# Will this change to a Trainium2 kernel pass its check?

The kernel runs 3 model parts in a row (internlm, longf, tinymoe) on the 8 cores of one Trainium2 chip. It is written with Tile and Bass and kept as a source tree under src/, which a build step joins into one file. The check builds it, runs it in the instruction-level simulator with the race detector on, and compares the outputs with a reference. The source before the change passes.

## The change

~~~diff
--- a/src/internlm/loads.py
+++ b/src/internlm/loads.py
@@ -17,11 +17,11 @@
     yield x[0]
     yield from projection_loads(k, plan, 0, (1, 2))
     yield x[1]
+    yield from projection_loads(k, plan, 1, (1, 2))
     yield from angle_loads(k, plan, 0)
-    yield from projection_loads(k, plan, 1, (1, 2))
+    yield x[2]
     yield from projection_loads(k, plan, 0, (0,))
     yield from projection_loads(k, plan, 1, (0,))
-    yield x[2]
     yield from angle_loads(k, plan, 1)
     yield from x[3:]
 def output_loads(k, plan, core):
--- a/src/internlm/plan.py
+++ b/src/internlm/plan.py
@@ -7,12 +7,11 @@
         a = k.arena
         tiles = range(TILES)
         self.x = [a.sbuf("x", [P, WIDTH], BF16, C + 4096 * i, "load-attn1") for i in tiles]
-        size, at, self.w = STEPS // CHUNKS, C + 20_480, []
-        for c in range(CHUNKS):
-            self.w.append([])
-            for name, width in WEIGHTS:
-                self.w[c].append(a.sbuf(name, [P, size, width], BF16, at, "load-attn1"))
-                at += size * width * 2
+        s, self.w = k.area(C + 20_480, C + 36_864), [[None] * len(WEIGHTS) for _ in range(CHUNKS)]
+        for w in (1, 2, 0):
+            for c in range(CHUNKS):
+                name, width = WEIGHTS[w]
+                self.w[c][w] = s.take(name, [P, STEPS // CHUNKS, width], BF16, "load-attn1" if w else "load-attn2")
         self.xT = Ring(a, "xT", [P, STEPS, P], BF16, A, 2, "attn1")
         s = k.area(GATHERED, D + 36_864)
         self.near_parts = {i: s.take("near_parts", [P, READ], BF16, "load-attn2") for i in tiles if i}
@@ -22,7 +21,7 @@
         self.y_near = {i: s.take("y_near", [P, READ], BF16, "load-attn2") for i in tiles if i}
         self.y_rows = {i: s.take("y_rows", [ROWS, READ], BF16, "attn1-ffn2") for i in tiles if i}
         self.x_rows = s.take("x_rows", [OWN, WIDTH], BF16, "load-crit2")
-        self.first_xT = a.sbuf("first_xT", [P, STEPS, P], BF16, s.at, "attn1")
+        self.first_xT = a.sbuf("first_xT", [P, STEPS, P], BF16, s.at, "attn1-attn2")
         self.y_far = s.take("y_far", [OWN, FAR], BF16, "crit2-moe")
         self.y_first = s.take("y_first", [ROWS, READ], BF16, "crit2-moe")
         self.far = k.nc.dram_tensor("far", [CORES, OWN, FAR], BF16)
--- a/src/score.py
+++ b/src/score.py
@@ -20,6 +20,8 @@
 flip_query = step("flip_query")
 weigh = step("weigh")
 flip_weights = step("flip_weights")
+begin_weights = step("begin_weights")
+end_weights = step("end_weights")
 mix = step("mix")
 near_part = step("near_part")
 near_sum = step("near_sum")
@@ -67,23 +69,24 @@
 load_lower = step("load_lower")
 INTERNLM = (
     spread_gain(), wake(20), scale(0), flip(0), stats(0), load_w_o(), load_biases(), load_rows(), load_lift(1),
-    kv(0, 0), scale(1), flip(1), stats(1), scale(2), kv(0, 1), turn_key(), load_heads(), late_consts(),
-    kv(1, 0), flip(2), kv(1, 1), flip_key(), q(1, 0), stats(2), q(1, 1), scale(3), turn(1), stats(3),
-    kv(2, 0), flip(3), kv(2, 1), flip_heads(1), q(2, 0), weigh(1), q(2, 1), scale(4), turn(2),
-    kv(3, 0), flip_weights(1), kv(3, 1), flip_heads(2), mix(1), q(3, 0), weigh(2), near_part(1), q(3, 1), turn(3), stats(4),
-    flip(4), flip_weights(2), kv(4, 0), flip_heads(3), mix(2), weigh(3), kv(4, 1), near_part(2), near_sum(1), q(4, 0), q(4, 1),
-    flip_weights(3), turn(4), mix(3), q(0, 0), near_part(3), q(0, 1), mark(1), load_lift(0, after=1), load_lower(0),
+    kv(0, 0), scale(1), flip(1), stats(1), kv(0, 1), turn_key(), scale(2), load_heads(),
+    kv(1, 0), kv(1, 1), flip_key(), flip(2), stats(2), q(1, 0), q(1, 1), scale(3), turn(1),
+    kv(2, 0), flip(3), stats(3), kv(2, 1), flip_heads(1), q(2, 0), weigh(1), q(2, 1), scale(4), turn(2), late_consts(),
+    kv(3, 0), flip_weights(1), kv(3, 1), flip_heads(2), mix(1), q(3, 0), weigh(2), q(3, 1), turn(3), near_part(1), stats(4),
+    flip(4), flip_weights(2), kv(4, 0), flip_heads(3), mix(2), weigh(3), kv(4, 1), near_part(2), q(4, 0), q(4, 1),
+    flip_weights(3), turn(4), mix(3), flip_heads(4), near_part(3),
 )
 CROSSING = (
-    turn_query(), near_sum(2), near_consts(), flip_heads(4), flip_query(), weigh(4), flip2(0), project2(0), near_sum(3), flip_heads2(0),
-    flip_weights(4), weigh(0), flip2(1), mix(4), project2(1), near_part(4), flip_heads2(1), flip2(2), project2(2), flip_heads2(2),
+    near_sum(1), near_sum(2), near_sum(3), mark_sent(1), load_lift(0, 0, after=1), near_consts(), flip2(0), project2(0), flip2(1),
+    flip_heads2(0), project2(1), flip_heads2(1), begin_weights(4), flip2(2), project2(2), end_weights(4), flip_heads2(2),
 )
 LONGF = (
-    near_attend(0), near(0), near_attend(1), flip_weights(0), far_part(1), near_attend(2), near_attend(3), mix(0),
-    flip_rows(), weigh2(0), near_sum(4),
-    near(1), far_part(2), near(2), near(3), near(4), near(5), near(6),
-    far_part(3), weigh2(1), flip2(3), project2(3), load_small(),
-    near(7), mark_sent(3), load_lift(2, after=3), flip_heads2(3), far_part(4), far_part(0), load_own(), widen_gain(),
+    near_attend(0), near(0), near_attend(1), flip_weights(4), near_attend(2), mix(4), near_attend(3), mark_sent(2),
+    load_lift(0, 1, after=2), load_lower(0),
+    near_part(4), q(0, 0), q(0, 1), turn_query(), flip_rows(), flip_query(), far_part(1), weigh(0),
+    near(1), near(2), far_part(2), near_sum(4), near(3), near(4), near(5), near(6),
+    flip_weights(0), mix(0), far_part(3), flip2(3), project2(3), load_small(),
+    near(7), mark_sent(3), load_lift(2, after=3), flip_heads2(3), far_part(4), far_part(0), weigh2(0), weigh2(1), load_own(), widen_gain(),
 )
 TINYMOE = (
     flip3(), far_sum(), links(), flip_weights2(0), mix2(0), weigh2(2), flip_weights2(1), lift(0, 0), mix2(1), lift(0, 1),
~~~

## Review

The diff adds the steps begin_weights and end_weights, and stretches first_xT to attn2 while splitting w's lifetimes. Which definitions and uses of these names, and of flip_weights, mark and mark_sent, does src/ hold?

~~~text
$ grep -rnE 'begin_weights|end_weights|flip_weights\b|first_xT|mark_sent|def mark|def step|load_lift|load_lower|near_sum|attn2' src
src/tinymoe/plan.py:7:    (A, "proj1-moe", A + 2 * MATRIX, "attn2-moe"),
src/tinymoe/plan.py:36:        self.gain_raw = s.take("gain3", [P, STEPS // 2, 2], BF16, "attn2-moe2")
src/tinymoe/plan.py:37:        self.gain = s.take("gain3_wide", [P, STEPS // 2, 2], F32, "attn2-moe2")
src/tinymoe/plan.py:38:        self.gates = s.take("gates", [TOKENS, EXPERTS], BF16, "attn2-moe2")
src/tinymoe/pipeline.py:10:    def step(self, k, plan, x, before, sums):
src/score.py:6:def step(name):
src/score.py:22:flip_weights = step("flip_weights")
src/score.py:25:near_sum = step("near_sum")
src/score.py:48:mark_sent = step("mark_sent")
src/score.py:66:load_lift = step("load_lift")
src/score.py:67:load_lower = step("load_lower")
src/score.py:69:    spread_gain(), wake(20), scale(0), flip(0), stats(0), load_w_o(), load_biases(), load_rows(), load_lift(1),
src/score.py:73:    kv(3, 0), flip_weights(1), kv(3, 1), flip_heads(2), mix(1), q(3, 0), weigh(2), near_part(1), q(3, 1), turn(3), stats(4),
src/score.py:74:    flip(4), flip_weights(2), kv(4, 0), flip_heads(3), mix(2), weigh(3), kv(4, 1), near_part(2), near_sum(1), q(4, 0), q(4, 1),
src/score.py:75:    flip_weights(3), turn(4), mix(3), q(0, 0), near_part(3), q(0, 1), mark(1), load_lift(0, after=1), load_lower(0),
src/score.py:78:    turn_query(), near_sum(2), near_consts(), flip_heads(4), flip_query(), weigh(4), flip2(0), project2(0), near_sum(3), flip_heads2(0),
src/score.py:79:    flip_weights(4), weigh(0), flip2(1), mix(4), project2(1), near_part(4), flip_heads2(1), flip2(2), project2(2), flip_heads2(2),
src/score.py:82:    near_attend(0), near(0), near_attend(1), flip_weights(0), far_part(1), near_attend(2), near_attend(3), mix(0),
src/score.py:83:    flip_rows(), weigh2(0), near_sum(4),
src/score.py:86:    near(7), mark_sent(3), load_lift(2, after=3), flip_heads2(3), far_part(4), far_part(0), load_own(), widen_gain(),
src/score.py:91:    weigh2(3), mix2(2), lift(0, 2), lift(0, 3), flip_weights2(3), mix2(3), own(0), load_lower(1), load_lift(3),
src/score.py:92:    load_lower(2), lift(1, 0), scales(), send_far(), lift(1, 1), lift(1, 2), factors(), gate(0), lift(1, 3), gate(1),
src/score.py:93:    spread_norm(0), spread_norm(1), lower(0), lift(2, 0), lift(2, 1), own(1), lift(2, 2), lift(2, 3), own(2), mark_sent(6),
src/score.py:94:    load_lift(4, after=6), load_lower(3), load_lower(4), gate(2), lower(1), expert(3), own_lift(0), own_lift(1), own_lift(2),
src/schedule.py:74:            "begin_weights": lambda i: attention1.begin_weights(k, p, i),
src/schedule.py:75:            "end_weights": lambda i: attention1.end_weights(k, p, i),
src/schedule.py:76:            "flip_weights": lambda i: attention1.flip_weights(k, p, i),
src/schedule.py:79:            "near_sum": lambda i: output1.near_sum(k, self.link, p, i),
src/schedule.py:106:            lambda: attention2.flip_weights(k, p, group),
src/schedule.py:121:            "mark_sent": lambda n: k.marks.pass_by(k.nc.gpsimd, n),
src/schedule.py:138:            "flip_weights2": lambda j: attention2.flip_weights(k, p, tile(j)),
src/schedule.py:155:        def step(x):
src/schedule.py:173:            "load_lift": lambda x, *which: self.load(loads3.lift_loads(k, p, x, which or (0, 1))),
src/schedule.py:174:            "load_lower": lambda x: self.load(loads3.lower_loads(k, p, x)),
src/internlm/tokens.py:21:    xT = plan.flipped[i] = plan.xT.take() if i else plan.first_xT
src/internlm/output.py:24:def near_sum(k, link, plan, i):
src/internlm/plan.py:18:        self.near_parts = {i: s.take("near_parts", [P, READ], BF16, "load-attn2") for i in tiles if i}
src/internlm/plan.py:22:        self.y_near = {i: s.take("y_near", [P, READ], BF16, "load-attn2") for i in tiles if i}
src/internlm/plan.py:25:        self.first_xT = a.sbuf("first_xT", [P, STEPS, P], BF16, s.at, "attn1")
src/internlm/plan.py:30:        self.near_part = Ring(a, "near_part", [P, READ], BF16, B + 33_792, 2, "attn1-attn2")
(65 lines in all)
~~~

The grep showed begin_weights and end_weights wired at schedule.py:74-75, mark_sent as a pass_by on gpsimd at 121, and load_lift with an optional pair at 173. How do these steps, load and the stages around them run?

~~~text
$ cat -n src/schedule.py | sed -n '20,99p'
20	from src.tinymoe import experts as experts3
21	from src.tinymoe import loads as loads3
22	from src.tinymoe import output as output3
23	from src.tinymoe import tokens as tokens3
24	from src.tinymoe.pipeline import Pipeline
25	from src.tinymoe.plan import Plan as Plan3
26	LATER_SENDS = 8
27	class Schedule:
28	    def __init__(self, k):
29	        self.k = k
30	        self.one, self.two, self.three = Plan1(k), Plan2(k), Plan3(k)
31	        self.links = ExitStack()
32	        self.link = self.mark = None
33	        self.steps = self.internlm() | self.longf() | self.tinymoe()
34	    def connect(self, outs, sends, stream=None, spare=0):
35	        self.links.close()
36	        self.link = self.links.enter_context(exchange(self.k.tc, outs, sends, stream, spare))
37	    def play(self, steps):
38	        for step in steps:
39	            self.mark = step.after
40	            self.steps[step.name](*step.numbers)
41	    def load(self, loads):
42	        self.k.stream.load(loads, self.mark)
43	    def begin(self):
44	        self.load(loads1.first_loads(self.k, self.one))
45	        self.core, self.pool_core = self.k.nc.sync.partition_id(), self.k.nc.gpsimd.partition_id()
46	        one, two = self.one, self.two
47	        arrivals = (*one.near_parts.values(), *one.y_near.values(), *one.far_parts, two.near_mix_all, two.near_parts, two.near_out_rows)
48	        self.connect([t[:] for t in arrivals], len(arrivals), spare=LATER_SENDS)
49	    def internlm(self):
50	        k, p = self.k, self.one
51	        def kv(i, c):
52	            if c == 0:
53	                qkv1.open_bank(k, p, i)
54	            qkv1.project(k, p, i, c, (1, 2), c == 0, (i, c) == (0, 1))
55	        def q(i, c):
56	            if (i, c) == (0, 0):
57	                qkv1.open_bank(k, p, i)
58	            qkv1.project(k, p, i, c, (0,), (i, c) == (0, 0), c == 1)
59	        return {
60	            "load_w_o": lambda: self.load(loads1.output_loads(k, p, self.core)),
61	            "stats": lambda i: tokens1.statistics(k, p, i),
62	            "flip": lambda i: tokens1.flip_tokens(k, p, i),
63	            "spread_gain": lambda: tokens1.spread_gain(k, p),
64	            "scale": lambda i: tokens1.scale_tokens(k, p, i),
65	            "kv": kv,
66	            "q": q,
67	            "turn": lambda i: qkv1.turn_heads(k, p, i),
68	            "turn_key": lambda: qkv1.turn_heads(k, p, 0, qkv1.KEY),
69	            "turn_query": lambda: qkv1.turn_heads(k, p, 0, qkv1.QUERY),
70	            "flip_key": lambda: qkv1.flip_heads(k, p, 0, qkv1.KEY),
71	            "flip_query": lambda: qkv1.flip_heads(k, p, 0, qkv1.QUERY),
72	            "flip_heads": lambda i: qkv1.flip_heads(k, p, i),
73	            "weigh": lambda i: attention1.weigh(k, p, i),
74	            "begin_weights": lambda i: attention1.begin_weights(k, p, i),
75	            "end_weights": lambda i: attention1.end_weights(k, p, i),
76	            "flip_weights": lambda i: attention1.flip_weights(k, p, i),
77	            "mix": lambda i: attention1.mix_values(k, p, i),
78	            "near_part": lambda i: output1.near_part(k, self.link, p, i),
79	            "near_sum": lambda i: output1.near_sum(k, self.link, p, i),
80	            "far_part": lambda i: output1.far_part(k, self.link, p, i),
81	            "far_sum": lambda: output1.far_sum(k, p),
82	            "send_far": lambda: output1.send_far(self.link, p),
83	            "store_near": lambda *tiles: output1.store_near(k, p, tiles),
84	            "store_far": lambda: output1.store_far(k, self.link, p),
85	        }
86	    def longf(self):
87	        k, p = self.k, self.two
88	        def last_links():
89	            arrivals = (p.mix_all, p.midT_all, *p.parts, self.three.parts, self.three.y_all)
90	            self.connect([*(t[:] for t in arrivals), self.one.far[:, :, :], self.one.first[:, :, :]], 8, "last")
91	        group = attention2.near_group()
92	        tile = attention2.tile_group
93	        near_steps = (
94	            lambda: near.begin_projection(k, p, self.one),
95	            lambda: near.end_projection(k, p),
96	            lambda: near.norm_mid(k, p),
97	            lambda: near.flip_mid(k, p),
98	            lambda: near.lift(k, p),
99	            lambda: near.begin_lower(k, p),
~~~

The same grep lines point to the later half of schedule.py, where the marks and load_lift and load_lower stand. How do load_lift and load_lower queue their transfers, and what do mark and mark_sent do?

~~~text
$ cat -n src/schedule.py | sed -n '100,179p'
100	            lambda: near.lower(k, self.link, p),
101	            lambda: near.sum_parts(k, self.link, p),
102	        )
103	        near_attention = (
104	            lambda: attention2.score_heads(k, p, group),
105	            lambda: attention2.soften(k, p, group),
106	            lambda: attention2.flip_weights(k, p, group),
107	            lambda: (attention2.mix_values(k, p, group, p.near_mix[:]), attention2.gather_near(self.link, p)),
108	        )
109	        own_steps = (
110	            lambda: attention2.scatter_own(self.link, p),
111	            lambda: own.project(k, p),
112	            lambda: own.gather_mid(k, self.link, p),
113	            lambda: own.scatter_parts(self.link, p, 0),
114	            lambda: own.scatter_parts(self.link, p, 1),
115	            lambda: own.add(k, p),
116	            lambda: own.finish(k, p),
117	            lambda: own.send(self.link, p),
118	        )
119	        return {
120	            "mark": lambda n: k.marks.pass_by(k.nc.tensor, n),
121	            "mark_sent": lambda n: k.marks.pass_by(k.nc.gpsimd, n),
122	            "hold_sends": lambda n: k.marks.hold_sends(n),
123	            "late_consts": lambda: k.consts.late(),
124	            "wake": lambda n: keep_warm(k.nc, k.flips.take("warm", [P, P], F32)[:], k.consts.ident[:], n),
125	            "warm": lambda n, bank=0: keep_warm(k.nc, k.arena.psum("warm", [P, 512], F32, bank)[:], p.w_o[:, 0, 0:512], 2 * n),
126	            "near_consts": lambda: near.constants(k, p),
127	            "flip_rows": lambda: params2.flip_rows(k, p),
128	            "spread_norm": lambda n: own.spread_norm(k, p, n),
129	            "flip2": lambda j: tokens2.flip_tokens(k, p, self.one, j),
130	            "project2": lambda j: qkv2.project(k, p, j),
131	            "flip_heads2": lambda j: qkv2.flip_heads(k, p, j),
132	            "links": last_links,
133	            "load_heads": lambda: self.load(loads2.head_loads(k, p, self.pool_core)),
134	            "load_biases": lambda: self.load(loads2.bias_loads(k, p, self.core)),
135	            "load_rows": lambda: self.load(loads2.row_loads(k, p)),
136	            "load_own": lambda: loads2.load_own_rows(k, p, self.one),
137	            "weigh2": lambda j: attention2.weigh(k, p, tile(j)),
138	            "flip_weights2": lambda j: attention2.flip_weights(k, p, tile(j)),
139	            "mix2": lambda j: attention2.mix_values(k, p, tile(j), attention2.owned(p, j)),
140	            "near_attend": lambda n: near_attention[n](),
141	            "near": lambda n: near_steps[n](),
142	            "own": lambda n: own_steps[n](),
143	            "own_lift": lambda f: own.lift(k, p, f),
144	            "own_lower": lambda s: own.lower(k, p, s),
145	        }
146	    def tinymoe(self):
147	        k, p = self.k, self.three
148	        sums, hidden = {}, {}
149	        def lift(x, *quarters):
150	            for quarter in quarters or range(4):
151	                experts3.lift(k, p, x, quarter, sums.setdefault(x, []))
152	        def gate(x):
153	            hidden[x] = experts3.gate(k, p, x, sums[x])
154	        pipeline = Pipeline(k.tc)
155	        def step(x):
156	            hidden[x] = pipeline.step(k, p, x, hidden[x - 1], self.sums)
157	        def lower(x):
158	            if x == 0:
159	                self.sums = experts3.output_banks(k)
160	            experts3.lower(k, p, x, hidden[x], self.sums)
161	        last_steps = (
162	            lambda: (output3.partial(k, p, self.sums), output3.scatter(self.link, p)),
163	            lambda: output3.finish(k, self.link, p),
164	            lambda: self.link.collect(
165	                [self.two.landed, p.landed],
166	                lambda: (own.store_output(k, self.two), output3.store(k, p)),
167	                ENGINE.SP,
168	                ENGINE.Activation,
169	            ),
170	        )
171	        return {
172	            "load_small": lambda: self.load(loads3.small_loads(k, p)),
173	            "load_lift": lambda x, *which: self.load(loads3.lift_loads(k, p, x, which or (0, 1))),
174	            "load_lower": lambda x: self.load(loads3.lower_loads(k, p, x)),
175	            "widen_gain": lambda: k.nc.scalar.copy(p.gain[:], p.gain_raw[:]),
176	            "flip3": lambda: tokens3.flip_tokens(k, p, self.two),
177	            "scales": lambda: tokens3.scales(k, p),
178	            "factors": lambda: tokens3.factors(k, p),
179	            "lift": lift,
~~~

schedule.py:120 passes mark on tensor and 121 passes mark_sent on gpsimd, so the diff's mark_sent(1) in place of mark(1) changes the engine; 173 hands its further numbers to lift_loads. Hazards to close: what is kept between begin_weights(4) and flip_weights(4), the w and first_xT lifetimes, and the mark numbers. What do begin_weights and end_weights hold, as named at schedule.py:74-75?

~~~text
$ cat -n src/internlm/attention.py | sed -n '1,70p'
1	from src.common.evac import copy
2	from src.common.pe import chain, flip
3	from src.common.softmax import exponents, normalize
4	from src.common.types import BF16, F32, P
5	from src.internlm.config import HEAD, QUERIES, SCALE, TILES
6	BANK_TILES = 4
7	def score(k, plan, i, g):
8	    ring = k.pairs if i < BANK_TILES else k.wide
9	    out = ring.take("score", [P, i + 1, P], F32)
10	    query, keys = plan.qkT[:, i, g, :], plan.qkT[:, :, QUERIES, :]
11	    for first in range(0, i + 1, BANK_TILES):
12	        last = min(first + BANK_TILES, i + 1)
13	        k.nc.tensor.matmul(out[:, first:last, :], lhsT=query, rhs=keys[:, first:last, :], start=True, stop=last <= i)
14	    chain(k.nc, out[:, i, :], [(k.consts.ident[:], k.consts.upto[:])], start=False)
15	    return out
16	def begin_weights(k, plan, i):
17	    scores = [score(k, plan, i, g)[:].rearrange("t j r -> t (j r)") for g in range(QUERIES)]
18	    tiles = plan.weighted[i] = [plan.weights.take() for _ in range(QUERIES)]
19	    flat = [t[:].rearrange("t j r -> t (j r)")[:, : (i + 1) * P] for t in tiles]
20	    plan.scored[i] = flat, plan.small.take()[:]
21	    exponents(k.nc, flat, scores, SCALE, plan.scored[i][1])
22	def end_weights(k, plan, i):
23	    normalize(k.nc, *plan.scored[i])
24	def weigh(k, plan, i):
25	    begin_weights(k, plan, i)
26	    end_weights(k, plan, i)
27	def flip_weights(k, plan, i):
28	    count = i + 1
29	    turned = plan.weightsT.take()
30	    for g, engine in enumerate(("dve", "act")):
31	        bank = k.turns.take("turn", [P, count, P], BF16)
32	        flip(k.nc, bank, [plan.weighted[i][g][:, j, :] for j in range(count)], k.consts.ident)
33	        copy(k.nc, engine, turned[:, :count, g, :], bank[:])
34	    plan.weighted[i] = turned
35	def mix_values(k, plan, i):
36	    out = k.mixes.take("mix", [HEAD, QUERIES, P], F32)
37	    chain(k.nc, out[:], [(plan.v[:, j, :], plan.weighted[i][:, j]) for j in range(i + 1)])
38	    plan.mixed[i] = plan.mix.take()
39	    copy(k.nc, "act", plan.mixed[i][:], out[:])
~~~

Lines 16-26 split weigh into exponents and normalize, and score at line 8 takes k.wide for tile 4; the rings of weights and small are made elsewhere. Where does plan.py, named in the diff, place them, w, first_xT and everything near them?

~~~text
$ cat -n src/internlm/plan.py | sed -n '1,75p'
1	from src.common.arena import A, B, C, D, Ring
2	from src.common.memory import GATHERED, WORK, WORK_END, X_OWN, Y_ALL
3	from src.common.types import BF16, CORES, F32, P
4	from src.internlm.config import ANGLE_PARTS, CHUNKS, FAR, HEAD, OWN, QUERIES, READ, ROWS, STEPS, TILES, TURNED, WEIGHTS, WIDTH
5	class Plan:
6	    def __init__(self, k):
7	        a = k.arena
8	        tiles = range(TILES)
9	        self.x = [a.sbuf("x", [P, WIDTH], BF16, C + 4096 * i, "load-attn1") for i in tiles]
10	        size, at, self.w = STEPS // CHUNKS, C + 20_480, []
11	        for c in range(CHUNKS):
12	            self.w.append([])
13	            for name, width in WEIGHTS:
14	                self.w[c].append(a.sbuf(name, [P, size, width], BF16, at, "load-attn1"))
15	                at += size * width * 2
16	        self.xT = Ring(a, "xT", [P, STEPS, P], BF16, A, 2, "attn1")
17	        s = k.area(GATHERED, D + 36_864)
18	        self.near_parts = {i: s.take("near_parts", [P, READ], BF16, "load-attn2") for i in tiles if i}
19	        self.far_parts = [s.take("far_parts", [P, FAR if i else WIDTH], BF16, "load-crit2") for i in tiles]
20	        self.w_o = s.take("w_o", [P, QUERIES, WIDTH], BF16, "load-crit2")
21	        s = k.area(Y_ALL, Y_ALL + 20_480)
22	        self.y_near = {i: s.take("y_near", [P, READ], BF16, "load-attn2") for i in tiles if i}
23	        self.y_rows = {i: s.take("y_rows", [ROWS, READ], BF16, "attn1-ffn2") for i in tiles if i}
24	        self.x_rows = s.take("x_rows", [OWN, WIDTH], BF16, "load-crit2")
25	        self.first_xT = a.sbuf("first_xT", [P, STEPS, P], BF16, s.at, "attn1")
26	        self.y_far = s.take("y_far", [OWN, FAR], BF16, "crit2-moe")
27	        self.y_first = s.take("y_first", [ROWS, READ], BF16, "crit2-moe")
28	        self.far = k.nc.dram_tensor("far", [CORES, OWN, FAR], BF16)
29	        self.first = k.nc.dram_tensor("first", [CORES, ROWS, READ], BF16)
30	        self.near_part = Ring(a, "near_part", [P, READ], BF16, B + 33_792, 2, "attn1-attn2")
31	        self.far_part = Ring(a, "far_part", [P, WIDTH], BF16, B + 25_600, 2, "proj1-attn2")
32	        self.junk = Ring(a, "junk", [P, WIDTH], BF16, A + 24_576, 1, "load-attn1")
33	        self.xg = Ring(a, "xg", [P, WIDTH], BF16, A + 28_672, 2, "load-attn1")
34	        self.gain = a.sbuf("gain", [P, WIDTH], BF16, B + 25_600, "load-attn1")
35	        self.gain_row = a.sbuf("gain_row", [1, WIDTH], BF16, B + 29_696, "load")
36	        s = k.area(WORK, WORK_END)
37	        self.angles = [
38	            [s.take(name, [P, len(part), HEAD // 2], BF16, "load-attn1") for name in ("cos", "sin")] for part in ANGLE_PARTS
39	        ]
40	        self.root = s.take("root", [P, TILES], F32, "load-attn1")
41	        self.mean_square = s.take("mean_square", [P, TILES], F32, "load-attn1")
42	        self.raw = s.ring("raw", [P, TURNED, HEAD], BF16, 1, "attn1")
43	        self.qk = s.ring("qk", [P, TURNED, HEAD], BF16, 1, "attn1")
44	        self.part = s.ring("part", [P, 2, TURNED, HEAD], BF16, 1, "attn1")
45	        self.qkT = s.take("qkT", [P, TILES, TURNED, P], BF16, "attn1")
46	        self.v = s.take("v", [P, TILES, HEAD], BF16, "attn1")
47	        self.weights = s.ring("weights", [P, TILES, P], BF16, 2, "attn1")
48	        self.weightsT = s.ring("weightsT", [P, TILES, QUERIES, P], BF16, 1, "attn1")
49	        self.small = s.ring("small", [P, 4, QUERIES], F32, 4, "attn1")
50	        self.mix = k.area(X_OWN, Y_ALL).ring("mix", [P, QUERIES, P], BF16, TILES, "attn1-attn2")
51	        self.scaled, self.flipped, self.projected, self.heads, self.scored, self.weighted, self.mixed = {}, {}, {}, {}, {}, {}, {}
52	    def angles_of(self, i):
53	        part = next(n for n, tiles in enumerate(ANGLE_PARTS) if i in tiles)
54	        return [t[:, i - ANGLE_PARTS[part][0], :] for t in self.angles[part]]
~~~

The diff sets lifetimes by names such as load-attn2. Which tiles claim which region and life in src/?

~~~text
$ grep -rnE '"[a-z0-9]+-(attn|crit|moe|ffn|near|proj|gate|end|load|out)[a-z0-9]*"|"attn1"|"attn2"|PHASES|phases|GATHERED|^    *[A-D], |MATRIX\b|^[A-D],|^[A-D] =|LIVES|Ring\(.*"(crit|attn|proj)' src
src/tinymoe/plan.py:2:from src.common.memory import GATHERED, WORK, WORK_END
src/tinymoe/plan.py:5:MATRIX = 12_288
src/tinymoe/plan.py:7:    (A, "proj1-moe", A + 2 * MATRIX, "attn2-moe"),
src/tinymoe/plan.py:8:    (B, "load-moe", B + 2 * MATRIX, "crit2-moe"),
src/tinymoe/plan.py:9:    (C + MATRIX, "ffn2-moe", C, "moe"),
src/tinymoe/plan.py:10:    (A, "moe2", A + 2 * MATRIX, "moe2"),
src/tinymoe/plan.py:11:    (B, "moe2", B + 2 * MATRIX, "moe2"),
src/tinymoe/plan.py:19:            self.up.append(a.sbuf("up", [P, STEPS, HIDDEN], BF16, lift + MATRIX, lift_life))
src/tinymoe/plan.py:22:        self.gated = s.ring("gated", [P, HIDDEN_STEPS, TOKENS], F32, 2, "moe-moe2")
src/tinymoe/plan.py:23:        self.lifted = s.ring("lifted", [P, HIDDEN_STEPS, TOKENS], F32, 2, "moe-moe2")
src/tinymoe/plan.py:24:        self.hT = s.take("hT", [P, STEPS, TOKENS], BF16, "moe-moe2")
src/tinymoe/plan.py:25:        self.root = s.take("root3", [P, TOKENS], F32, "moe-moe2")
src/tinymoe/plan.py:26:        self.factor = s.take("factor", [P, EXPERTS, TOKENS], F32, "moe-moe2")
src/tinymoe/plan.py:28:        d = k.area(D + 3520, GATHERED)
src/tinymoe/plan.py:33:        self.yT = d.take("yT", [P, source, TOKENS], BF16, "moe-moe2")
src/tinymoe/plan.py:35:        self.hidden = k.area(D, D + 1536).ring("hidden3", [P, HIDDEN_STEPS, TOKENS], BF16, 2, "moe-moe2")
src/tinymoe/plan.py:36:        self.gain_raw = s.take("gain3", [P, STEPS // 2, 2], BF16, "attn2-moe2")
src/tinymoe/plan.py:37:        self.gain = s.take("gain3_wide", [P, STEPS // 2, 2], F32, "attn2-moe2")
src/tinymoe/plan.py:38:        self.gates = s.take("gates", [TOKENS, EXPERTS], BF16, "attn2-moe2")
src/tinymoe/plan.py:39:        s = k.area(GATHERED, GATHERED + 10_240)
src/tinymoe/plan.py:40:        self.parts = s.take("parts3", [TOKENS, CORES, COLUMNS], BF16, "ffn2-out")
src/tinymoe/plan.py:41:        self.y_all = s.take("y3_all", [TOKENS, CORES, COLUMNS], BF16, "ffn2-out")
src/tinymoe/plan.py:42:        self.total = s.take("total3", [TOKENS, COLUMNS], BF16, "ffn2-out")
src/tinymoe/plan.py:43:        self.part = a.sbuf("part3", [TOKENS, WIDTH], BF16, C, "moe2-out")
src/internlm/plan.py:2:from src.common.memory import GATHERED, WORK, WORK_END, X_OWN, Y_ALL
src/internlm/plan.py:9:        self.x = [a.sbuf("x", [P, WIDTH], BF16, C + 4096 * i, "load-attn1") for i in tiles]
src/internlm/plan.py:14:                self.w[c].append(a.sbuf(name, [P, size, width], BF16, at, "load-attn1"))
src/internlm/plan.py:16:        self.xT = Ring(a, "xT", [P, STEPS, P], BF16, A, 2, "attn1")
src/internlm/plan.py:17:        s = k.area(GATHERED, D + 36_864)
src/internlm/plan.py:18:        self.near_parts = {i: s.take("near_parts", [P, READ], BF16, "load-attn2") for i in tiles if i}
src/internlm/plan.py:19:        self.far_parts = [s.take("far_parts", [P, FAR if i else WIDTH], BF16, "load-crit2") for i in tiles]
src/internlm/plan.py:20:        self.w_o = s.take("w_o", [P, QUERIES, WIDTH], BF16, "load-crit2")
src/internlm/plan.py:22:        self.y_near = {i: s.take("y_near", [P, READ], BF16, "load-attn2") for i in tiles if i}
src/internlm/plan.py:23:        self.y_rows = {i: s.take("y_rows", [ROWS, READ], BF16, "attn1-ffn2") for i in tiles if i}
src/internlm/plan.py:24:        self.x_rows = s.take("x_rows", [OWN, WIDTH], BF16, "load-crit2")
src/internlm/plan.py:25:        self.first_xT = a.sbuf("first_xT", [P, STEPS, P], BF16, s.at, "attn1")
src/internlm/plan.py:26:        self.y_far = s.take("y_far", [OWN, FAR], BF16, "crit2-moe")
src/internlm/plan.py:27:        self.y_first = s.take("y_first", [ROWS, READ], BF16, "crit2-moe")
src/internlm/plan.py:30:        self.near_part = Ring(a, "near_part", [P, READ], BF16, B + 33_792, 2, "attn1-attn2")
src/internlm/plan.py:31:        self.far_part = Ring(a, "far_part", [P, WIDTH], BF16, B + 25_600, 2, "proj1-attn2")
(95 lines in all)
~~~

plan.py line 25 gives first_xT life attn1 before the change, line 10 starts w at C plus 20480, and lines 42-49 end the attention tiles at attn1. The phase order was not shown. What does arena.py, imported at plan.py line 1, define?

~~~text
$ grep -rnE '^.+$' src/common/arena.py
1:from math import prod
2:from src.common.types import BYTES
3:SLOT = 36_864
4:A, B, C, D = (n * SLOT for n in range(4))
5:SMALL = 4 * SLOT
6:END = 212_800
7:BANK = 2048
8:PHASES = ("load", "attn1", "proj1", "attn2", "crit2", "ffn2", "moe", "moe2", "out")
9:def size_of(shape, dtype):
10:    return -(-prod(shape[1:]) * BYTES[dtype] // 32) * 32
11:class Arena:
12:    def __init__(self, tc, stack):
13:        self.pool = stack.enter_context(tc.sbuf_pool(name="arena", bufs=1))
14:        self.banks = stack.enter_context(tc.psum_pool(name="banks", bufs=1))
15:        self.spots = []
16:        self.count = 0
17:    def fresh(self, name):
18:        self.count += 1
19:        return f"{name}_{self.count}"
20:    def claim(self, name, at, size, life):
21:        first, last = (PHASES.index(x) for x in (life.split("-") * 2)[:2])
22:        assert at % 32 == 0 and at + size <= END, (name, at, size)
23:        for other, lo, hi, since, until in self.spots:
24:            clash = at < hi and lo < at + size and first <= until and since <= last
25:            assert not clash, f"{name} and {other} share bytes"
26:        self.spots.append((name, at, at + size, first, last))
27:    def put(self, name, shape, dtype, at):
28:        label = self.fresh(name)
29:        return self.pool.tile(list(shape), dtype, name=label, tag=label, offset=at)
30:    def sbuf(self, name, shape, dtype, at, life):
31:        self.claim(name, at, size_of(shape, dtype), life)
32:        return self.put(name, shape, dtype, at)
33:    def psum(self, name, shape, dtype, bank):
34:        assert bank + -(-prod(shape[1:]) * BYTES[dtype] // BANK) <= 8, name
35:        label = self.fresh(name)
36:        return self.banks.tile(list(shape), dtype, name=label, tag=label, offset=bank * BANK)
37:class Area:
38:    def __init__(self, arena, start, end):
39:        self.arena, self.at, self.end = arena, start, end
40:    def _room(self, name, shape, dtype, count=1):
(64 lines in all)
~~~

Bytes that the longer w and later attention may share lie in other plans. Which tiles does the longf plan place, at which offsets and with which lives?

~~~text
$ grep -rnE '^.*(sbuf|Ring|area|take|ring|psum)\(.*$|^ +\([A-D].*$|^(WORK|WORK_END|GATHERED|Y_ALL|X_OWN).*$' src/longf/plan.py
8:        s = k.area(WEIGHTS2, X_OWN)
9:        self.w_qkv = s.take("w2_qkv", [P, STEPS, QKV], BF16, "load-attn2")
10:        self.w_o = s.take("w2_o", [P, STEPS, WIDTH], BF16, "load-ffn2")
11:        self.w_up = s.take("w2_up", [P, STEPS, HIDDEN_STEPS * P], BF16, "load-ffn2")
12:        self.w_down = s.take("w2_down", [P, HIDDEN_STEPS, WIDTH], BF16, "load-ffn2")
13:        s = k.area(BIASES, WORK)
14:        self.rows = s.take("rows", [ROWS, WIDTH], BF16, "load-ffn2")
15:        self.b_up = s.take("b_up", [HIDDEN_STEPS, P], BF16, "load-ffn2")
20:        s = k.area(EARLY, LATE)
21:        self.weights = s.ring("weights2", [P, 3, P], BF16, 4, "attn2-crit2")
22:        self.weightsT = s.ring("weights2T", [P, 3, P], BF16, 4, "attn2-crit2")
23:        self.small = s.ring("small2", [P, 4, HEADS], F32, 4, "attn2-crit2")
24:        self.qkv = s.take("qkv2", [P, TILES, QKV], BF16, "attn2-crit2")
25:        self.qkT = s.take("qk2T", [P, 2, TOKENS], BF16, "attn2-crit2")
26:        s = k.area(WORK, WORK_END - 1760)
27:        self.mix = s.take("mix2", [P, TOKENS], BF16, "attn2-ffn2")
28:        self.mix_all = s.take("mix2_all", [P, CORES, OWN], BF16, "attn2-ffn2")
29:        self.near_wide = s.take("near_wide", [NEAR, WIDTH], BF16, "crit2")
33:        s = k.area(LATE, LATE + 24_576)
34:        self.xT = s.ring("x2T", [P, STEPS, P], BF16, 2, "attn2-crit2")
35:        self.near_mix = s.take("near_mix", [P, NEAR], BF16, "attn2-crit2")
36:        self.near_mask = s.take("near_mask", [NEAR, NEAR_TILES * P], BF16, "attn2-crit2")
37:        self.picks = [s.take("pick", [P, NEAR], BF16, "attn2-crit2") for _ in range(2)]
38:        self.near_hidden = s.take("near_hidden", [P, HIDDEN_STEPS, NEAR], BF16, "crit2")
39:        self.near_midT = s.take("near_midT", [P, STEPS, NEAR], BF16, "crit2")
40:        self.near_part = s.take("near_part", [NEAR, WIDTH], BF16, "crit2")
41:        self.near_rows = s.take("near_rows", [NEAR_OWN, WIDTH], BF16, "crit2")
42:        self.near_owners = s.take("near_owners", [NEAR, NEAR_OWN], BF16, "attn2-crit2")
43:        s = k.area(D + 3520, D + 8192)
44:        self.near_mix_all = s.take("near_mix_all", [P, CORES, NEAR], BF16, "load-crit2")
45:        self.near_parts = s.take("near_parts", [NEAR, WIDTH], BF16, "load-crit2")
46:        self.near_out_rows = a.sbuf("near_out_rows", [NEAR, WIDTH], BF16, D, "load-crit2")
47:        s = k.area(D + 1536, D + 3520)
48:        self.norms = s.take("norms", [P, 2, HALF], BF16, "attn2-ffn2")
49:        self.params = s.take("params", [P, 2 * STEPS + 1, 8], F32, "attn2-ffn2")
50:        s = k.area(WORK_END - 1760, WORK_END)
51:        self.scratch = s.ring("scratch2", [P, 24], F32, 2, "crit2-ffn2")
53:        s = k.area(X_OWN, Y_ALL)
54:        self.total = s.take("total2", [P, STEPS, OWN], BF16, "ffn2")
55:        self.midT = s.take("mid2T", [P, STEPS, OWN], BF16, "ffn2")
(52 lines in all)
~~~

arena.py line 8 orders the phases, and lines 23-25 refuse a tile whose bytes and phases both overlap those of an earlier one; longf/plan.py puts mix2, mix2_all and near_wide in WORK, the area of the late attention of tile 0. Which constants decide those bytes, and from which ring comes the bank that q(0) opens?

~~~text
$ grep -rnE 'psum\(|^(WORK|EARLY|LATE|BIASES|TOKENS|OWN|HEAD|TILES|QUERIES|NEAR|X_OWN|GATHERED|Y_ALL|WEIGHTS2?|TURNED|STEPS|ANGLE_PARTS|WIDTH|FAR|READ|ROWS)\b.*=|def open_bank|def fresh|near_wide|projected\[' src
src/tinymoe/experts.py:41:    return [k.arena.psum("down3", [TOKENS, BANK_COLUMNS], F32, bank) for bank in (1, 6, 7)][: WIDTH // BANK_COLUMNS]
src/tinymoe/config.py:1:TOKENS = 96
src/tinymoe/config.py:2:WIDTH = 1536
src/tinymoe/config.py:6:STEPS = WIDTH // 128
src/schedule.py:125:            "warm": lambda n, bank=0: keep_warm(k.nc, k.arena.psum("warm", [P, 512], F32, bank)[:], p.w_o[:, 0, 0:512], 2 * n),
src/internlm/config.py:2:TOKENS = 640
src/internlm/config.py:3:WIDTH = 2048
src/internlm/config.py:4:TILES = TOKENS // 128
src/internlm/config.py:7:HEAD = 128
src/internlm/config.py:8:QUERIES = 2
src/internlm/config.py:9:STEPS = WIDTH // 128
src/internlm/config.py:10:TURNED = QUERIES + 1
src/internlm/config.py:12:WEIGHTS = (("w_q", QUERIES * HEAD), ("w_k", HEAD), ("w_v", HEAD))
src/internlm/config.py:14:ANGLE_PARTS = (range(1), range(1, TILES))
src/internlm/config.py:15:READ = 768
src/internlm/config.py:16:FAR = WIDTH - READ
src/internlm/config.py:17:OWN = TILES * ROWS
src/internlm/output.py:7:NEAR = rows.columns(0, READ, READ // 2)
src/internlm/qkv.py:10:def open_bank(k, plan, i):
src/internlm/qkv.py:11:    plan.projected[i] = k.heads.take("qkv", [P, QKV], F32)
src/internlm/qkv.py:13:    out, xT = plan.projected[i], plan.flipped[i]
src/internlm/qkv.py:22:    root, qkv = plan.root[:, i : i + 1], plan.projected[i]
src/common/arena.py:17:    def fresh(self, name):
src/common/arena.py:33:    def psum(self, name, shape, dtype, bank):
src/common/arena.py:55:        return self.arena.psum(name, shape, dtype, bank)
src/common/consts.py:3:ROWS = P // CORES
src/common/memory.py:3:WEIGHTS2 = CONSTANTS_END
src/common/memory.py:4:X_OWN = WEIGHTS2 + 23_040
src/common/memory.py:5:Y_ALL = X_OWN + 2560
src/common/memory.py:6:BIASES = Y_ALL + 5 * 4096
src/common/memory.py:7:WORK = BIASES + 1792
src/common/memory.py:9:EARLY = C
src/common/memory.py:10:LATE = C + 12_288
src/common/memory.py:11:GATHERED = D + 8192
src/longf/config.py:1:TOKENS = 512
src/longf/config.py:2:WIDTH = 768
src/longf/config.py:3:TILES = TOKENS // 128
src/longf/config.py:4:HEAD = 64
src/longf/config.py:7:STEPS = WIDTH // 128
src/longf/config.py:11:OWN = TOKENS // 8
(45 lines in all)
~~~

The banks of the rings were not shown; schedule.py lines 93-102 split near into eight steps of near.py, and q(0) now falls between near(0) and near(1). Which statements does near.py hold for begin_projection, end_projection and the later steps?

~~~text
$ grep -rnE '^(def |    [a-z]).*$' src/longf/near.py
11:def constants(k, plan):
12:    nc = k.nc
13:    for n, pick in enumerate(plan.picks):
16:    nc.gpsimd.memset(plan.near_mask[:], 0.0)
17:    keep(nc, plan.near_mask[:], 1, ALU.is_ge, WINDOW - 1, -2, MASKED)
18:    keep(nc, plan.near_mask[:], -1, ALU.is_ge, WINDOW + 1, 2, MASKED)
19:    k.consts.spread_owners(plan.near_owners[:])
20:def half_tiles(k, name, count=NEAR):
21:    return [k.near.take(name, [count, HALF], F32) for _ in range(2)]
22:def wide_chain(k, out, pairs, start, stop, halves=(0, 1)):
23:    for h in halves:
25:def begin_projection(k, plan, before):
26:    out = plan.near_out = half_tiles(k, "near_out")
27:    bias = (k.consts.row(ROW_O, ROWS, NEAR), plan.rows[:])
28:    wide_chain(k, out, [bias, *((pick[:], rows_of(before, n)) for n, pick in enumerate(plan.picks))], True, False)
29:def end_projection(k, plan):
30:    wide_chain(k, plan.near_out, [(plan.near_mix_all[:, r, :], plan.w_o[:, r, :]) for r in range(WORKERS)], False, True)
31:def norm_rows(k, plan, out, sums):
32:    count, halves = out.shape[0], [t[:] for t in sums]
33:    scratch = plan.scratch.take()[:count]
34:    row_stats(k.nc, scratch[:, 12:14], halves, scratch[:, 0:12])
35:    standardize(k.nc, [out[:, half] for half in HALVES], halves, scratch[:, 12:14], EPS, scratch[:, 14:17], k.consts.half[:count, :])
36:def norm_mid(k, plan):
37:    norm_rows(k, plan, plan.near_wide[:], plan.near_out)
38:def flip_mid(k, plan):
39:    for h, engine in enumerate(("act", "dve")):
46:def lift(k, plan):
47:    bank = k.sums.take("near_hidden", [P, HIDDEN_STEPS, NEAR], F32)
48:    ones = k.consts.ident[0:HIDDEN_STEPS, 0:HIDDEN_STEPS].unsqueeze(2).to_broadcast([HIDDEN_STEPS, HIDDEN_STEPS, NEAR])
49:    k.nc.tensor.matmul(bank[:], lhsT=plan.b_up[:], rhs=ones, start=True, stop=False)
50:    for f in range(HIDDEN_STEPS):
53:    k.nc.scalar.activation(plan.near_hidden[:], bank[:], FN.Gelu_apprx_tanh)
54:def begin_lower(k, plan):
55:    out = plan.near_down = half_tiles(k, "near_down")
56:    wide_chain(k, out, [(k.consts.row(ROW_DOWN, ROWS, NEAR, k.consts.eighth), plan.rows[:])], True, False)
57:    for s in range(STEPS):
60:def lower(k, link, plan):
61:    pairs = [(plan.near_hidden[:, f, :], plan.w_down[:, f, :]) for f in range(HIDDEN_STEPS)]
62:    for h, engine in enumerate(("act", "dve")):
65:    rows.scatter(link, plan.near_parts[:], plan.near_part[:])
(45 lines in all)
~~~

The banks come from rings: qkv.py line 11 takes k.heads, near.py line 21 takes k.near twice for near_out, opened in near(0) and still read in near(2), and attention.py line 8 takes k.pairs or k.wide. What does src/common hold of these rings, the semaphores and WORK_END?

~~~text
$ grep -rnE 'self\.[a-z, self.]+ = |Banks?\(|psum|^(WORK_END|CONSTANTS_END|CONSTANTS)\b|def (take|pass_by|hold_sends|load)\b|wait_ge|sem' src/common
src/common/first.py:10:def send(tc, handle, sem, pairs):
src/common/first.py:18:            handle.remote_dma(landing(rank), src, remote_sem=sem, pid=first.pnc, routing_id=first.rid, dma_engine_mask=mask)
src/common/first.py:28:            for sem, gain, landings in received:
src/common/first.py:29:                handle.wait_inc(sem, gain, acquire=landings)
src/common/arena.py:13:        self.pool = stack.enter_context(tc.sbuf_pool(name="arena", bufs=1))
src/common/arena.py:14:        self.banks = stack.enter_context(tc.psum_pool(name="banks", bufs=1))
src/common/arena.py:15:        self.spots = []
src/common/arena.py:16:        self.count = 0
src/common/arena.py:33:    def psum(self, name, shape, dtype, bank):
src/common/arena.py:39:        self.arena, self.at, self.end = arena, start, end
src/common/arena.py:45:    def take(self, name, shape, dtype, life):
src/common/arena.py:51:        self.arena, self.places, self.turn = arena, banks[::width], 0
src/common/arena.py:52:    def take(self, name, shape, dtype):
src/common/arena.py:55:        return self.arena.psum(name, shape, dtype, bank)
src/common/arena.py:58:        self.arena, self.name, self.shape, self.dtype, self.at, self.count, self.turn = arena, name, list(shape), dtype, at, count, 0
src/common/arena.py:59:        self.size = size_of(shape, dtype)
src/common/arena.py:61:    def take(self):
src/common/stream.py:12:        self.tc, self.nc, self.marks, self.count = tc, tc.nc, marks, 0
src/common/stream.py:13:        self.hard = cycle([tc.alloc_semaphore(f"stream_{n}") for n in range(ring)])
src/common/stream.py:14:        self.soft = cycle([tc.alloc_semaphore(f"soft_{n}") for n in range(soft)])
src/common/stream.py:15:    def load(self, loads, mark=None):
src/common/stream.py:19:            with self.tc.tile_critical(name=f"load_{self.count}", done={(sem, 16): [load.tile] for sem, load in group}):
src/common/stream.py:22:                for sem, load in group:
src/common/stream.py:23:                    getattr(self.nc, load.queue).dma_start(out=load.out, in_=load.src).then_inc(sem, 16)
src/common/order.py:3:        self.tc, self.sems = tc, {}
src/common/order.py:4:    def pass_by(self, engine, n):
src/common/order.py:5:        self.sems[n] = self.tc.alloc_semaphore(f"mark_{n}")
src/common/order.py:6:        engine.nop().then_inc(self.sems[n], 1)
src/common/order.py:8:        queue.wait_ge(self.sems[n], 1)
src/common/order.py:9:    def hold_sends(self, n):
src/common/consts.py:11:        self.nc = nc
src/common/consts.py:12:        self.ident = area.take("ident", [P, P], BF16, "load-out")
src/common/consts.py:13:        self.one = area.take("one", [P, 1], BF16, "load-out")
src/common/consts.py:14:        self.upto = area.take("upto", [P, P], BF16, "load-out")
src/common/consts.py:15:        self.since = area.take("since", [P, P], BF16, "load-out")
src/common/consts.py:16:        self.half = area.take("half", [P, 1], F32, "load-out")
src/common/consts.py:17:        self.eighth = area.take("eighth", [P, P], BF16, "load-out")
src/common/consts.py:18:        self.owned = area.take("owned", [P, PAD + ROWS + PAD], BF16, "load-out")
src/common/memory.py:8:WORK_END = END
src/common/exchange.py:6:        self.tc, self.handle, self.used = tc, handle, spare
(67 lines in all)
~~~

The grep showed one semaphore per mark number (order.py lines 4-8) and WORK_END equal to END, but no ring's banks. One hazard outweighs the rest: near_out across weigh(0). The k.heads, k.near and k.pairs uses read above lead to their constructor. Which banks does program.py give them?

~~~text
$ cat -n src/common/program.py | sed -n '1,50p'
1	from src.common.arena import END, SMALL, Area, Arena, Banks
2	from src.common.consts import Consts
3	from src.common.order import Marks
4	from src.common.stream import Stream
5	CONSTANTS_END = SMALL + 1376
6	class Program:
7	    def __init__(self, tc, ins, outs, stack):
8	        self.tc, self.nc, self.ins, self.outs = tc, tc.nc, ins, outs
9	        self.arena = Arena(tc, stack)
10	        self.consts = Consts(self.nc, Area(self.arena, SMALL, CONSTANTS_END))
11	        self.marks = Marks(tc)
12	        self.stream = Stream(tc, self.marks)
13	        self.flips = Banks(self.arena, [0, 1])
14	        self.spread = Banks(self.arena, [2, 3, 4, 5])
15	        self.pairs = Banks(self.arena, [2, 3])
16	        self.wide = Banks(self.arena, [2, 3, 4, 5], width=2)
17	        self.turns = Banks(self.arena, [5, 4])
18	        self.mixes = Banks(self.arena, [5])
19	        self.heads = Banks(self.arena, [6, 7])
20	        self.parts = Banks(self.arena, [4, 5])
21	        self.far = Banks(self.arena, [6, 7])
22	        self.near = Banks(self.arena, [2, 3])
23	        self.scores = Banks(self.arena, [4, 5, 0, 1, 4, 5, 4, 5, 4, 5])
24	        self.sums = Banks(self.arena, [6, 7])
25	        self.lifts = Banks(self.arena, [2, 3, 4, 5])
26	        self.lone = Banks(self.arena, [0])
27	        self.own = Banks(self.arena, [0, 4, 5])
28	    def area(self, start=CONSTANTS_END, end=END):
29	        return Area(self.arena, start, end)
~~~

program.py lines 15 and 22 answered the question: pairs and near both own banks 2 and 3. The changed score.py puts weigh(0) between near(0) and near(1), inside the life of near_out. Some of the other hazards are open. Does the check stop on slots that wait on each other?

## Verdict

1. The change lengthens the lives of w_q and first_xT, turns mark(1) into mark_sent(1), adds mark 2, and moves tile 0's query work. Before, weigh(0) ran in CROSSING, ahead of near(0); now it runs in LONGF after near(0) and before near(1).
2. near.py:20-28 takes two near_out tiles from k.near and starts their sums with stop=False. near.py:29-30 completes them in near(1), and norm_mid, near(2), reads them at line 37.
3. weigh(0) calls begin_weights; attention.py:8-17 takes two score tiles from k.pairs. program.py:15 and 22 give pairs and near the same banks, 2 and 3. The PSUM function at arena.py:33-36 has no check of lives.
4. The score matmuls would need near_out's release, after norm_mid; norm_mid needs end_projection, which stands behind those matmuls on the tensor engine. This is a cycle. That Tile waits for the slot rather than letting the bytes be overwritten is likely, but its code was not read; a bad read is the alternative.
5. SBUF: near_wide lies at WORK+2048 to 3584, below qkT at WORK+4416, so it spares qkT, v and the weights. Raw, qk and part lie under it, and turn_query and flip_query precede near(2).
6. Marks use one semaphore per number (order.py:5-8). Other uses of mark 2, the stream's semaphore cycle and scratch2 against the late weightsT stay open, and weigh less.

Forecast: deadlock.

## The check

~~~text
tile_stack_internlm_longf_tinymoe.py: 40 modules, 1521 lines
E   concourse.bass_interp.DeadlockException: Deadlock detected!
E   Tile score_265_1285 (needed by I-1286, InstMatmult from src/internlm/attention.py:13) is waiting for a slot of tag 'score_265' (without tag= or offset=, a tile's tag is its name) of pool 'banks' (bufs=1); live tiles on the bytes of that tag's free slots: near_out_237_1133.
E   If tiles on the same bytes must be live at the same time, give one of them other bytes, for example with offset= or a larger ring window.
Core 0 deadlocked waiting for tile slot score_265_1285 (space=PSUM, bytes=262144, tag=Some("score_265_banks_100")) in I-1286
(cores stuck: [0]; every core's waits and its program are in check.log)
1 failed
~~~

## Finding the cause

The check stopped at the build: score_265, from attention.py:13, waits for banks that near_out_237 holds, as forecast. The steps around near(0), weigh(0) and near(1) decide which one can move. Where do they stand in the changed score.py, and what follows them?

~~~text
$ cat -n src/score.py | sed -n '69,104p'
69	load_lower = step("load_lower")
70	INTERNLM = (
71	    spread_gain(), wake(20), scale(0), flip(0), stats(0), load_w_o(), load_biases(), load_rows(), load_lift(1),
72	    kv(0, 0), scale(1), flip(1), stats(1), kv(0, 1), turn_key(), scale(2), load_heads(),
73	    kv(1, 0), kv(1, 1), flip_key(), flip(2), stats(2), q(1, 0), q(1, 1), scale(3), turn(1),
74	    kv(2, 0), flip(3), stats(3), kv(2, 1), flip_heads(1), q(2, 0), weigh(1), q(2, 1), scale(4), turn(2), late_consts(),
75	    kv(3, 0), flip_weights(1), kv(3, 1), flip_heads(2), mix(1), q(3, 0), weigh(2), q(3, 1), turn(3), near_part(1), stats(4),
76	    flip(4), flip_weights(2), kv(4, 0), flip_heads(3), mix(2), weigh(3), kv(4, 1), near_part(2), q(4, 0), q(4, 1),
77	    flip_weights(3), turn(4), mix(3), flip_heads(4), near_part(3),
78	)
79	CROSSING = (
80	    near_sum(1), near_sum(2), near_sum(3), mark_sent(1), load_lift(0, 0, after=1), near_consts(), flip2(0), project2(0), flip2(1),
81	    flip_heads2(0), project2(1), flip_heads2(1), begin_weights(4), flip2(2), project2(2), end_weights(4), flip_heads2(2),
82	)
83	LONGF = (
84	    near_attend(0), near(0), near_attend(1), flip_weights(4), near_attend(2), mix(4), near_attend(3), mark_sent(2),
85	    load_lift(0, 1, after=2), load_lower(0),
86	    near_part(4), q(0, 0), q(0, 1), turn_query(), flip_rows(), flip_query(), far_part(1), weigh(0),
87	    near(1), near(2), far_part(2), near_sum(4), near(3), near(4), near(5), near(6),
88	    flip_weights(0), mix(0), far_part(3), flip2(3), project2(3), load_small(),
89	    near(7), mark_sent(3), load_lift(2, after=3), flip_heads2(3), far_part(4), far_part(0), weigh2(0), weigh2(1), load_own(), widen_gain(),
90	)
91	TINYMOE = (
92	    flip3(), far_sum(), links(), flip_weights2(0), mix2(0), weigh2(2), flip_weights2(1), lift(0, 0), mix2(1), lift(0, 1),
93	    flip_weights2(2),
94	    weigh2(3), mix2(2), lift(0, 2), lift(0, 3), flip_weights2(3), mix2(3), own(0), load_lower(1), load_lift(3),
95	    load_lower(2), lift(1, 0), scales(), send_far(), lift(1, 1), lift(1, 2), factors(), gate(0), lift(1, 3), gate(1),
96	    spread_norm(0), spread_norm(1), lower(0), lift(2, 0), lift(2, 1), own(1), lift(2, 2), lift(2, 3), own(2), mark_sent(6),
97	    load_lift(4, after=6), load_lower(3), load_lower(4), gate(2), lower(1), expert(3), own_lift(0), own_lift(1), own_lift(2),
98	    own_lower(0), own_lower(1), own_lower(2), own(3), own_lower(3), own_lower(4), own_lower(5), own(4),
99	    store_near(1, 2, 3, 4), store_far(), expert(4), own(5), lower(4), finish(0), own(6), own(7), finish(1), finish(2),
100	)
~~~

A moved near(0) would hold banks 2 and 3 only from its new place, so other takers matter. Which functions in src/ take from the rings of program.py lines 13-27, and do any take banks 2 or 3 between near(0) and near(2)?

~~~text
$ grep -rnE 'k\.(flips|spread|pairs|wide|turns|mixes|heads|parts|far|near|scores|sums|lifts|lone|own)\b' src
src/tinymoe/tokens.py:10:        bank, mine = k.flips.take("flip", [P, SOURCE_STEPS // 2, TOKENS], BF16), range(b, SOURCE_STEPS, 2)
src/tinymoe/tokens.py:21:    total = k.sums.take("squares", [TOKENS, 1], F32)
src/tinymoe/tokens.py:32:    root = k.sums.take("root", [P, TOKENS], F32)
src/tinymoe/tokens.py:35:    factor = k.sums.take("factor", [P, EXPERTS, TOKENS], F32)
src/tinymoe/experts.py:5:    return [k.lifts.take("lift", [P, HIDDEN_STEPS, TOKENS], F32) for _ in range(count)]
src/schedule.py:124:            "wake": lambda n: keep_warm(k.nc, k.flips.take("warm", [P, P], F32)[:], k.consts.ident[:], n),
src/internlm/tokens.py:10:        columns, bank = slice(n * size, (n + 1) * size), k.spread.take("gain", [P, size], F32)
src/internlm/tokens.py:24:        bank = k.flips.take("flip", [P, HALF, P], BF16)
src/internlm/output.py:22:        share(k, k.parts, plan, i, columns, part[:, columns], engine)
src/internlm/output.py:26:        sums(k, k.flips, plan, [i], columns, [plan.near_parts[i][:, columns]], plan.y_rows[i][:, columns], engine)
src/internlm/output.py:34:        share(k, k.parts, plan, i, columns, out, ("act", "dve")[n % 2])
src/internlm/output.py:41:        sums(k, k.far, plan, tiles, columns, landings, out, ("act", "dve")[n % 2])
src/internlm/output.py:43:        sums(k, k.far, plan, [0], columns, [plan.far_parts[0][:, columns]], plan.y_first[:, columns], engine)
src/internlm/attention.py:8:    ring = k.pairs if i < BANK_TILES else k.wide
src/internlm/attention.py:31:        bank = k.turns.take("turn", [P, count, P], BF16)
src/internlm/attention.py:36:    out = k.mixes.take("mix", [HEAD, QUERIES, P], F32)
src/internlm/qkv.py:11:    plan.projected[i] = k.heads.take("qkv", [P, QKV], F32)
src/internlm/qkv.py:40:    bank = k.flips.take("flip", [P, len(heads), P], BF16)
src/longf/params.py:8:    bank = k.flips.take("flip", [P, BLOCKS, 8], BF16)
src/longf/tokens.py:9:    bank = k.flips.take("flip", [P, STEPS, P], BF16)
src/longf/near.py:21:    return [k.near.take(name, [count, HALF], F32) for _ in range(2)]
src/longf/near.py:40:        bank = k.flips.take("flip", [P, STEPS // 2, NEAR], BF16)
src/longf/near.py:47:    bank = k.sums.take("near_hidden", [P, HIDDEN_STEPS, NEAR], F32)
src/longf/own.py:10:    out = k.lone.take("out2", [P, HALF], F32)
src/longf/own.py:19:    bank = k.lone.take("flip", [P, BLOCKS, P], BF16)
src/longf/own.py:28:    out = k.sums.take("spread", [P, HALF], F32)
src/longf/own.py:34:    bank = k.own.take("hidden2", [P, TOKENS], F32)
src/longf/own.py:38:    bank = k.own.take("down2", [P, TOKENS], F32)
src/longf/own.py:53:    bank = k.lone.take("rows", [P, BLOCKS, P], F32)
src/longf/attention.py:23:    out = k.scores.take("score2", [group.count, width], F32)
src/longf/attention.py:44:        bank = k.flips.take("flip", [P, len(group.keys), group.count], BF16)
src/longf/attention.py:51:    sums = k.sums.take("mix2", [P, group.count], F32)
src/longf/qkv.py:7:    out = k.sums.take("qkv2", [P, QKV], F32)
src/longf/qkv.py:12:    bank = k.flips.take("flip", [P, 2, P], BF16)
~~~

near(0) reads rows_of(before, n) at near.py line 28, which is part of what it follows. Which lines of near.py give the operands of the chain and the later steps?

~~~text
$ cat -n src/longf/near.py | sed -n '1,75p'
1	from src.common import rows
2	from src.common.consts import MASKED, keep
3	from src.common.evac import copy
4	from src.common.norms import row_stats, scale_and_shift, standardize
5	from src.common.pe import chain, cut, flip
6	from src.common.types import ALU, BF16, F32, FN, P
7	from src.longf.config import EPS, HALF, HIDDEN_STEPS, NEAR, NEAR_OWN, ROW_DOWN, ROW_O, ROWS, STEPS, WIDTH, WINDOW, WORKERS
8	from src.longf.params import norm_of
9	from src.longf.tokens import rows_of
10	HALVES = (slice(0, HALF), slice(HALF, WIDTH))
11	def constants(k, plan):
12	    nc = k.nc
13	    for n, pick in enumerate(plan.picks):
14	        nc.gpsimd.memset(pick[:], 1.0)
15	        keep(nc, pick[:], -2, ALU.is_equal, n * P - 1, 1, 0.0)
16	    nc.gpsimd.memset(plan.near_mask[:], 0.0)
17	    keep(nc, plan.near_mask[:], 1, ALU.is_ge, WINDOW - 1, -2, MASKED)
18	    keep(nc, plan.near_mask[:], -1, ALU.is_ge, WINDOW + 1, 2, MASKED)
19	    k.consts.spread_owners(plan.near_owners[:])
20	def half_tiles(k, name, count=NEAR):
21	    return [k.near.take(name, [count, HALF], F32) for _ in range(2)]
22	def wide_chain(k, out, pairs, start, stop, halves=(0, 1)):
23	    for h in halves:
24	        chain(k.nc, out[h][:], [(lhsT, rhs[:, HALVES[h]]) for lhsT, rhs in pairs], start=start, stop=stop)
25	def begin_projection(k, plan, before):
26	    out = plan.near_out = half_tiles(k, "near_out")
27	    bias = (k.consts.row(ROW_O, ROWS, NEAR), plan.rows[:])
28	    wide_chain(k, out, [bias, *((pick[:], rows_of(before, n)) for n, pick in enumerate(plan.picks))], True, False)
29	def end_projection(k, plan):
30	    wide_chain(k, plan.near_out, [(plan.near_mix_all[:, r, :], plan.w_o[:, r, :]) for r in range(WORKERS)], False, True)
31	def norm_rows(k, plan, out, sums):
32	    count, halves = out.shape[0], [t[:] for t in sums]
33	    scratch = plan.scratch.take()[:count]
34	    row_stats(k.nc, scratch[:, 12:14], halves, scratch[:, 0:12])
35	    standardize(k.nc, [out[:, half] for half in HALVES], halves, scratch[:, 12:14], EPS, scratch[:, 14:17], k.consts.half[:count, :])
36	def norm_mid(k, plan):
37	    norm_rows(k, plan, plan.near_wide[:], plan.near_out)
38	def flip_mid(k, plan):
39	    for h, engine in enumerate(("act", "dve")):
40	        bank = k.flips.take("flip", [P, STEPS // 2, NEAR], BF16)
41	        flip(k.nc, bank, cut(plan.near_wide[:, HALVES[h]]), k.consts.ident)
42	        for n in range(STEPS // 2):
43	            s = h * STEPS // 2 + n
44	            gain, bias = norm_of(plan, "a", s)
45	            scale_and_shift(k.nc, engine, plan.near_midT[:, s, :], bank[:, n, :], gain, bias)
46	def lift(k, plan):
47	    bank = k.sums.take("near_hidden", [P, HIDDEN_STEPS, NEAR], F32)
48	    ones = k.consts.ident[0:HIDDEN_STEPS, 0:HIDDEN_STEPS].unsqueeze(2).to_broadcast([HIDDEN_STEPS, HIDDEN_STEPS, NEAR])
49	    k.nc.tensor.matmul(bank[:], lhsT=plan.b_up[:], rhs=ones, start=True, stop=False)
50	    for f in range(HIDDEN_STEPS):
51	        pairs = [(plan.w_up[:, s, f * P : (f + 1) * P], plan.near_midT[:, s, :]) for s in range(STEPS)]
52	        chain(k.nc, bank[:, f, :], pairs, start=False, stop=f == HIDDEN_STEPS - 1)
53	    k.nc.scalar.activation(plan.near_hidden[:], bank[:], FN.Gelu_apprx_tanh)
54	def begin_lower(k, plan):
55	    out = plan.near_down = half_tiles(k, "near_down")
56	    wide_chain(k, out, [(k.consts.row(ROW_DOWN, ROWS, NEAR, k.consts.eighth), plan.rows[:])], True, False)
57	    for s in range(STEPS):
58	        h, n = divmod(s, STEPS // 2)
59	        chain(k.nc, out[h][:, n * P : (n + 1) * P], [(plan.near_midT[:, s, :], k.consts.eighth[:])], start=False, stop=False)
60	def lower(k, link, plan):
61	    pairs = [(plan.near_hidden[:, f, :], plan.w_down[:, f, :]) for f in range(HIDDEN_STEPS)]
62	    for h, engine in enumerate(("act", "dve")):
63	        wide_chain(k, plan.near_down, pairs, False, True, [h])
64	        copy(k.nc, engine, plan.near_part[:, HALVES[h]], plan.near_down[h][:])
65	    rows.scatter(link, plan.near_parts[:], plan.near_part[:])
66	def sum_parts(k, link, plan):
67	    out = half_tiles(k, "near_sum", NEAR_OWN)
68	    wide_chain(k, out, [(plan.near_owners[:], plan.near_parts[:])], True, True)
69	    norm_rows(k, plan, plan.near_rows[:], out)
70	    rows.gather(link, plan.near_out_rows[:], plan.near_rows[:])
~~~

near.py lines 27-28 take a row of the constants, the rows, the picks and rows_of(before, n), and the ring takers of banks 2 and 3 by these names are near, pairs, wide, spread and lifts. The change also moves late_consts behind weigh(1), which reads upto. What does late in consts.py set?

~~~text
$ grep -rnE '^.+$' src/common/consts.py
1:from src.common.types import ALU, BF16, CORES, F32, FREE, P
2:MASKED = -(2.0**100)
3:ROWS = P // CORES
4:PAD = 4 * ROWS
5:def keep(nc, tile, columns, compare, base, step, fill):
6:    nc.gpsimd.affine_select(
7:        out=tile, in_=tile, pattern=[[columns, tile.shape[-1]]], compare_op=compare, fill=fill, base=base, channel_multiplier=step
8:    )
9:class Consts:
10:    def __init__(self, nc, area):
11:        self.nc = nc
12:        self.ident = area.take("ident", [P, P], BF16, "load-out")
13:        self.one = area.take("one", [P, 1], BF16, "load-out")
14:        self.upto = area.take("upto", [P, P], BF16, "load-out")
15:        self.since = area.take("since", [P, P], BF16, "load-out")
16:        self.half = area.take("half", [P, 1], F32, "load-out")
17:        self.eighth = area.take("eighth", [P, P], BF16, "load-out")
18:        self.owned = area.take("owned", [P, PAD + ROWS + PAD], BF16, "load-out")
19:        nc.gpsimd.memset(self.ident[:], 1.0)
20:        keep(nc, self.ident[:], -1, ALU.is_equal, 0, 1, 0.0)
21:        nc.gpsimd.memset(self.upto[:], 0.0)
22:        keep(nc, self.upto[:], -1, ALU.is_ge, 0, 1, MASKED)
23:        nc.gpsimd.memset(self.half[:], -0.5)
24:        nc.gpsimd.memset(self.eighth[:], 1.0 / CORES)
25:        keep(nc, self.eighth[:], -1, ALU.is_equal, 0, 1, 0.0)
26:    def late(self):
27:        self.nc.gpsimd.memset(self.one[:], 1.0)
28:        self.nc.gpsimd.memset(self.owned[:], 0.0)
29:        self.spread_owners(self.owned[:, PAD : PAD + ROWS])
30:        self.nc.gpsimd.memset(self.since[:], 0.0)
31:        keep(self.nc, self.since[:], 1, ALU.is_ge, 0, -1, MASKED)
32:    def spread_owners(self, out):
33:        rows = out.shape[-1]
34:        blocks = self.ident[: CORES * rows, : CORES * rows].rearrange("p (r t) -> p t r", t=rows)
35:        self.nc.vector.reduce_max(out, blocks, axis=FREE)
36:    def owners(self, tile=0, tiles=1):
37:        first = PAD - ROWS * tile
38:        return self.owned[:, first : first + ROWS * tiles]
39:    def row(self, which, rows, width, matrix=None):
40:        return (matrix or self.ident)[0:rows, which : which + 1].to_broadcast([rows, width])
~~~

The changed score passes mark 2 for the first time in lines 70-100, and perhaps holds sends elsewhere. What do order.py's marks do with a queue?

~~~text
$ grep -rnE '^.+$' src/common/order.py
1:class Marks:
2:    def __init__(self, tc):
3:        self.tc, self.sems = tc, {}
4:    def pass_by(self, engine, n):
5:        self.sems[n] = self.tc.alloc_semaphore(f"mark_{n}")
6:        engine.nop().then_inc(self.sems[n], 1)
7:    def hold(self, queue, n):
8:        queue.wait_ge(self.sems[n], 1)
9:    def hold_sends(self, n):
10:        with self.tc.tile_critical(name=f"hold_{n}", done={}):
11:            self.hold(self.tc.nc.gpsimd, n)
~~~

If near(0) moves behind weigh(0), near_out's new tiles follow the score tiles in banks 2 and 3. What does check.log say of the waits of each engine at the stop?

~~~text
$ grep -rnE 'near_out|score_26|waiting|live tiles|DVE|Activation.*wait' check.log
2:Core 0, ins I-1287, InstMatmult from src/common/pe.py:6 deadlocked waiting for instruction I-1286, InstMatmult from src/internlm/attention.py:13 to start in instruction I-1287
3:Core 0, ins I-1289, InstMatmult from src/internlm/attention.py:13 deadlocked waiting for instruction I-1287, InstMatmult from src/common/pe.py:6 to start in instruction I-1289
4:Core 0, ins I-1290, InstMatmult from src/common/pe.py:6 deadlocked waiting for instruction I-1289, InstMatmult from src/internlm/attention.py:13 to start in instruction I-1290
5:Core 0, ins I-1294, InstTensorReduce from src/common/softmax.py:5 deadlocked waiting for instruction I-1286, InstMatmult from src/internlm/attention.py:13 to complete in instruction I-1294
6:Core 0, ins I-1294, InstTensorReduce from src/common/softmax.py:5 deadlocked waiting for instruction I-1287, InstMatmult from src/common/pe.py:6 to complete in instruction I-1294
7:Core 0, ins I-1295, InstTensorScalarPtr from src/common/softmax.py:6 deadlocked waiting for instruction I-1294, InstTensorReduce from src/common/softmax.py:5 to complete in instruction I-1295
8:Core 0, ins I-1296, InstActivation from src/common/softmax.py:7 deadlocked waiting for instruction I-1295, InstTensorScalarPtr from src/common/softmax.py:6 to complete in instruction I-1296
9:Core 0, ins I-1296, InstActivation from src/common/softmax.py:7 deadlocked waiting for instruction I-1286, InstMatmult from src/internlm/attention.py:13 to complete in instruction I-1296
10:Core 0, ins I-1296, InstActivation from src/common/softmax.py:7 deadlocked waiting for instruction I-1294, InstTensorReduce from src/common/softmax.py:5 to complete in instruction I-1296
11:Core 0, ins I-1297, InstTensorReduce from src/common/softmax.py:5 deadlocked waiting for instruction I-1290, InstMatmult from src/common/pe.py:6 to complete in instruction I-1297
12:Core 0, ins I-1297, InstTensorReduce from src/common/softmax.py:5 deadlocked waiting for instruction I-1289, InstMatmult from src/internlm/attention.py:13 to complete in instruction I-1297
13:Core 0, ins I-1297, InstTensorReduce from src/common/softmax.py:5 deadlocked waiting for instruction I-1295, InstTensorScalarPtr from src/common/softmax.py:6 to start in instruction I-1297
14:Core 0, ins I-1298, InstTensorScalarPtr from src/common/softmax.py:6 deadlocked waiting for instruction I-1297, InstTensorReduce from src/common/softmax.py:5 to complete in instruction I-1298
15:Core 0, ins I-1299, InstActivation from src/common/softmax.py:7 deadlocked waiting for instruction I-1297, InstTensorReduce from src/common/softmax.py:5 to complete in instruction I-1299
16:Core 0, ins I-1299, InstActivation from src/common/softmax.py:7 deadlocked waiting for instruction I-1298, InstTensorScalarPtr from src/common/softmax.py:6 to complete in instruction I-1299
[cut]
~~~

The printed lines of check.log begin with I-1287 waiting for score matmul I-1286 from attention.py:13 to start, and show tensor, vector and activation work queued behind it; order.py and consts.py showed no fault in marks or late constants. Does opening near_out directly after weigh(0), with all moves of the change kept, let the kernel build and pass?

The message says that I-1286, the score matmul of attention.py:13, waits for the slot of score_265 in pool banks, and that near_out_237 is live on those bytes. near(0) at score.py line 84 takes near_out from k.near, and near.py:28 leaves its sums open until end_projection in near(1) and the reads of norm_mid in near(2), both on line 87. The change put weigh(0) at the end of line 86, between them. It takes scores from k.pairs, and program.py:15 and 22 give pairs and near banks 2 and 3. The score needs near_out released, near_out needs the matmuls of near(1), and these stand behind the score on the tensor engine. weigh(0) ran in CROSSING before near(0) until the change.

~~~diff
--- a/src/score.py
+++ b/src/score.py
@@ -81,10 +81,10 @@
     flip_heads2(0), project2(1), flip_heads2(1), begin_weights(4), flip2(2), project2(2), end_weights(4), flip_heads2(2),
 )
 LONGF = (
-    near_attend(0), near(0), near_attend(1), flip_weights(4), near_attend(2), mix(4), near_attend(3), mark_sent(2),
+    near_attend(0), near_attend(1), flip_weights(4), near_attend(2), mix(4), near_attend(3), mark_sent(2),
     load_lift(0, 1, after=2), load_lower(0),
     near_part(4), q(0, 0), q(0, 1), turn_query(), flip_rows(), flip_query(), far_part(1), weigh(0),
-    near(1), near(2), far_part(2), near_sum(4), near(3), near(4), near(5), near(6),
+    near(0), near(1), near(2), far_part(2), near_sum(4), near(3), near(4), near(5), near(6),
     flip_weights(0), mix(0), far_part(3), flip2(3), project2(3), load_small(),
     near(7), mark_sent(3), load_lift(2, after=3), flip_heads2(3), far_part(4), far_part(0), weigh2(0), weigh2(1), load_own(), widen_gain(),
 )
~~~

The build will likely get past score_265: the scores of tile 0 take banks 2 and 3 first, their exponents read and release them, and near_out follows and closes without another taker between. The run then likely passes; a second fault elsewhere in the change, such as scratch2 against weightsT, stays possible.

~~~text
tile_stack_internlm_longf_tinymoe.py: 40 modules, 1521 lines
Relative error of output 0 in the simulator: 3.788e-03
Relative error of output 1 in the simulator: 7.064e-03
Relative error of output 2 in the simulator: 8.037e-03
1 passed
~~~

The fix was run again with one part left out at a time (lines of the changed kernel):
- src/score.py:84: needed; without it: E   concourse.bass_interp.WorkerFailure: Worker process crashed during simulation: 1 (exit code 1), 2 (exit code 1), 3 (exit code 1), 4 (exit code 1), 5 (exit code 1), 6 (exit code 1), 7 (exit code 1)
- src/score.py:87: needed; without it: E   AttributeError: 'longf_plan__Plan' object has no attribute 'near_out'. Did you mean: 'near_mix'?

## Why

In src/score.py the change put weigh(0) after near(0) and before near(1). near(0) opens the near_out tiles; near.py:28 leaves their sums unfinished until end_projection in near(1), and norm_mid reads them in near(2). weigh(0) takes its score tiles from k.pairs, and program.py:15 and 22 give pairs and near the same banks, 2 and 3. Tile's scheduler stopped at the build: score_265, needed by the matmul of attention.py:13, waited for a slot on whose bytes near_out_237 was live, while the matmuls that finish near_out come after weigh(0) in src/score.py. Moving near(0) to directly after weigh(0), with the change's other moves kept, passed.

In these runs the kernel failed with weigh(0) between near(0) and near(1), and it passed with weigh(0) ahead of near(0), as in the source before the change.

Read before the verdict: src/schedule.py:20-99, src/schedule.py:100-179, src/internlm/attention.py:1-70, src/internlm/plan.py:1-75, src/common/program.py:1-50.
